# Will this change to a Trainium2 kernel pass its check?

The kernel runs 3 model parts in a row (vith, minicpm2, bitnet) on the 8 cores of one Trainium2 chip. It is written with Tile and Bass and kept as a source tree under src/, which a build step joins into one file. The check builds it, runs it in the instruction-level simulator with the race detector on, and compares the outputs with a reference. The source before the change passes.

## The change

~~~diff
--- a/src/bitnet/plan.py
+++ b/src/bitnet/plan.py
@@ -45,7 +45,7 @@
     ("b_out", (SEQS, OUT_COLS), BF16, "b_mlp", "end"),
     ("b_outall", (SEQS, CORES, OUT_COLS), BF16, "b_mlp", "end"),
 ]
-SPLITS = {"b_kraw": 6, "b_v": 6, "b_wo": 5, "b_wgate": 5, "b_wup": 5, "b_wdown": 8}
+SPLITS = {"b_kraw": 6, "b_v": 6, "b_wo": 5, "b_wgate": 5, "b_wup": 5, "b_wdown": 4}
 def _tiles(name, p=128):
     return lambda k: k.ins[name][:, :].rearrange("(t p) m -> p t m", p=p)
 def _part(lo, hi):
@@ -64,7 +64,7 @@
     Load("b_wo", _tiles("bitnet_w_o"), "b_qkv", cut=5),
     Load("b_wgate", _tiles("bitnet_w_gate"), "b_attn", lambda t: t[:, :, 0:HIDDEN], cut=5),
     Load("b_wup", _tiles("bitnet_w_up"), "b_oproj", lambda t: t[:, :, 0:HIDDEN], cut=5),
-    Load("b_wdown", lambda k: _tiles("bitnet_w_down", HID)(k)[0:96], "b_mlp", lambda t: t[0:96], cut=8),
-    *[Load("b_wdown", lambda k, i=i: _tiles("bitnet_w_down", HID)(k)[96:HID, 4 * i : 4 * i + 4], "b_mlp", lambda t: t[96:HID], piece=i) for i in range(8)],
+    Load("b_wdown", lambda k: _tiles("bitnet_w_down", HID)(k)[0:96], "b_mlp", lambda t: t[0:96], cut=4),
+    *[Load("b_wdown", lambda k, i=i: _tiles("bitnet_w_down", HID)(k)[96:HID, 8 * i : 8 * i + 8], "b_mlp", lambda t: t[96:HID], piece=i) for i in range(4)],
 ]
 
--- a/src/common/stream.py
+++ b/src/common/stream.py
@@ -1,6 +1,6 @@
 from src.common.arena import Split
 from src.common.section import section
-RING = 4
+RING = 5
 APART = 3
 class Load:
     def __init__(self, name, src, stage, view=lambda t: t[:], cut=1, piece=0):
--- a/src/schedule.py
+++ b/src/schedule.py
@@ -65,14 +65,14 @@
     qkv_b, attn = m_qkv.cut(k, B), m_attention.cut(k, (A, B), gap=2)
     weave(k, "m_rowsv0", v_output.turn(k, V0, (2, 3, 4)), (warm(k, 5, 3, 1), 0, 1))
     weave(k, "m_qkva", m_qkv.cut(k, A, m_qkv.WIDE).steps(), (m_norms.keep_input(k, A), 3, 1), (qkv_b.steps(1), 4, 1), (stream.beside(2, 2), 5, 1))
-    weave(k, "m_attna", attn.steps(6), (stream.beside(4, 2), 0, 1), (qkv_b.steps(), 0, 1), (warm(k, 2, 6, 1), 0, 1))
+    weave(k, "m_attna", attn.steps(6), (stream.beside(4, 2), 0, 1), (qkv_b.steps(), 0, 1))
     weave(k, "m_oproja", m_oproj.run(k, A), (attn.steps(1), 3, 1))
     m_oproj.share(k, A)
-    weave(k, "m_firstc", _v1_to_m(k), (attn.steps(2), 0, 2), (m_norms.keep_input(k, B), 3, 1), (warm(k, 0, 4, 1), 0, 1))
+    weave(k, "m_firstc", _v1_to_m(k), (attn.steps(2), 0, 2), (m_norms.keep_input(k, B), 3, 1))
     m_norms.share(k, C)
-    weave(k, "m_norm2a", m_norms.second(k, A), (stream.beside(2, 2), 0, 1), (attn.steps(2), 0, 1), (m_norms.keep_input(k, C), 2, 1), (warm(k, 0, 4, 1), 0, 1))
+    weave(k, "m_norm2a", m_norms.second(k, A), (stream.beside(2, 2), 0, 1), (attn.steps(2), 0, 1), (m_norms.keep_input(k, C), 2, 1))
     m_norms.share(k, A)
-    weave(k, "m_attnb", attn.steps(), (warm(k, 0, 3, 1), 0, 1))
+    weave(k, "m_attnb", attn.steps(), (warm(k, 0, 3, 3), 0, 1))
     weave(k, "m_gatea", m_mlp.gate_up(k, A, every=12).steps(), (stream.on_act(2), 0, 1), (stream.beside(5), 0, 1))
     weave(k, "m_downa", m_mlp.down(k, A))
     m_oproj.share(k, A)
@@ -84,7 +84,7 @@
     weave(k, "b_first", _a_to_bitnet(k), (warm(k, 0, 2, 2), 0, 1))
     b_norms.share(k)
     attn = m_attention.cut(k, (C,))
-    weave(k, "m_attnc0", attn.steps(4), (m_norms.second(k, B, bank=1), 0, 1), (m_output.turn(k, A, (2, 2)), 1, 1), (warm(k, 0, 4, 1), 0, 1))
+    weave(k, "m_attnc0", attn.steps(4), (m_norms.second(k, B, bank=1), 0, 1), (m_output.turn(k, A, (2, 2)), 1, 1), (warm(k, 0, 2, 2), 3, 1))
     m_norms.share(k, B)
     return attn
 def _a_to_bitnet(k):
@@ -104,7 +104,7 @@
     k.stage = "b_attn"
     weave(k, "b_padgate", b_mlp.pad(k, "b_wgate"))
     weave(k, "b_rope", b_rope.run(k), (stream.beside(3, 3), 0, 1), (warm(k, 3, 2, 1), 0, 1))
-    weave(k, "b_scores", b_scores.run(k, banks.B_KEYS, banks.B_ROWS, banks.B_BACK), (stream.beside(1), 0, 1), (gate_b.steps(2), 0, 1))
+    weave(k, "b_scores", b_scores.run(k, banks.B_KEYS, banks.B_ROWS, banks.B_BACK), (gate_b.steps(2), 0, 1))
     b_scores.share(k)
     k.stage = "b_oproj"
     weave(k, "b_padup", b_mlp.pad(k, "b_wup"))
@@ -119,10 +119,10 @@
     b_norms.share(k)
     m_oproj.share(k, B)
     gate_c = m_mlp.gate_up(k, C, every=12, tables=False)
-    weave(k, "m_gatec0", gate_c.steps(4))
+    weave(k, "m_gatec0", gate_c.steps(4), (stream.beside(3, 3), 3, 1))
     k.stage = "b_mlp"
-    weave(k, "b_gate", b_mlp.gate(k), (stream.beside(12, 6), 0, 1))
-    weave(k, "b_up", b_mlp.up(k), (stream.beside(8, 4), 0, 1))
+    weave(k, "b_gate", b_mlp.gate(k), (stream.beside(7, 4), 0, 1))
+    weave(k, "b_up", b_mlp.up(k), (stream.beside(3, 3), 0, 1))
     v_output.to_dram(k)
     b_mlp.share(k)
     weave(k, "m_finb", m_output.finish(k, B))
~~~

## Review

The change raises RING from 4 to 5, halves the pieces of b_wdown, moves beside steps and drops warm steps. How does RING in the stream module limit the loads in flight, and on which engine and semaphore are they issued?

~~~text
$ cat -n src/common/stream.py | sed -n '1,80p'
1	from src.common.arena import Split
2	from src.common.section import section
3	RING = 4
4	APART = 3
5	class Load:
6	    def __init__(self, name, src, stage, view=lambda t: t[:], cut=1, piece=0):
7	        self.name, self.src, self.stage, self.view, self.cut, self.piece = name, src, stage, view, cut, piece
8	    def pieces(self):
9	        return [(self, i) for i in range(self.cut)]
10	    def operands(self, k, i):
11	        buffer, src = k.sb[self.name], self.src(k)
12	        if isinstance(buffer, Split):
13	            dst = self.view(buffer.pieces[self.piece + i])
14	            return dst, src if self.cut == 1 else src[:, i * dst.shape[1] : (i + 1) * dst.shape[1]], (self.name, self.piece + i)
15	        dst = self.view(buffer)
16	        if self.cut == 1:
17	            return dst, src, self.name
18	        n = dst.shape[1]
19	        lo, hi = i * n // self.cut, (i + 1) * n // self.cut
20	        return dst[:, lo:hi], src[:, lo:hi], self.name
21	class Stream:
22	    def __init__(self, k, loads, apart, stages):
23	        self.k, self.stages, self.apart = k, stages, list(apart)
24	        self.queue = [piece for load in loads for piece in load.pieces()]
25	        self.issued, self.counts = 0, {}
26	        self.ring = [k.tc.alloc_semaphore(f"load{i}") for i in range(RING)]
27	        self.sems = [k.tc.alloc_semaphore(f"apart{i}") for i in range(APART)]
28	    def _issue(self):
29	        k, (load, i) = self.k, self.queue.pop(0)
30	        assert self.stages.index(load.stage) <= self.stages.index(k.stage), f"{load.name} is not due in {k.stage}"
31	        if self.counts.get("section") is not k.done:
32	            self.counts = {"section": k.done}
33	        slot = self.issued % RING
34	        sem, before = self.ring[slot], self.counts.get(slot, 0)
35	        if before:
36	            k.nc.sync.wait_ge(sem, before)
37	        dst, src, thing = load.operands(k, i)
38	        k.nc.sync.dma_start(dst, src).then_inc(sem, 16)
39	        self.counts[slot] = before + 16
40	        k.done.setdefault((sem, before + 16), []).extend(t[:] for t in k.sb.tensors(thing))
41	        self.issued += 1
42	    def on_act(self, count):
43	        k = self.k
44	        for sem in self.sems[:count]:
45	            load = self.apart.pop(0)
46	            assert load.cut == 1 and self.stages.index(load.stage) <= self.stages.index(k.stage), load.name
47	            dst, src, thing = load.operands(k, 0)
48	            k.nc.scalar.dma_start(dst, src).then_inc(sem, 16)
49	            k.done.setdefault((sem, 16), []).extend(t[:] for t in k.sb.tensors(thing))
50	            yield
51	    def now(self, count):
52	        for _ in range(count):
53	            with section(self.k, f"load_{self.issued}"):
54	                self._issue()
55	    def beside(self, count, each=1, behind="pe"):
56	        k = self.k
57	        line = getattr(k, behind)
58	        while not line.count:
59	            yield
60	        while count > 0:
61	            k.nc.sync.wait_ge(line.sem, line.count)
62	            for _ in range(min(each, count)):
63	                self._issue()
64	            count -= each
65	            yield
~~~

stream.py lines 31 to 40 answer it: RING semaphores are used in rotation on nc.sync, and a slot's earlier count is waited on before reuse; counts restart with each k.done. Now the plan is needed: which tiles, stages and lifetimes does src/bitnet/plan.py give to b_wdown and to the other loads?

~~~text
$ cat -n src/bitnet/plan.py | sed -n '1,75p'
1	from src.bitnet.config import COLS, DIM, HALF, HEADS, HID, HIDDEN, HID_TILES, KV, KV_COLS, MINE, OUT_COLS, PAIRS, PAST, Q_COLS, QKV, SEQS, TILES, WIDE, WIDTH
2	from src.common.hw import BF16, CORES, F32, MESH
3	from src.common.stream import Load
4	SHARDS = {
5	    **{f"bitnet_w_{n}": (None, MESH) for n in ("q", "k", "v", "o", "gate", "up", "down")},
6	    "bitnet_k_past": (MESH, None, None, None),
7	    "bitnet_v_past": (MESH, None, None, None),
8	}
9	ENTRIES = [
10	    ("b_kraw", (128, PAIRS, DIM), BF16, "v_qkv", "v_mlp"),
11	    ("b_kt", (128, PAIRS, PAST), BF16, "v_attn", "b_attn"),
12	    ("b_v", (128, PAIRS, DIM), BF16, "m_ab", "b_attn"),
13	    ("b_wqkv", (128, TILES, QKV), BF16, "m_ab", "b_qkv"),
14	    ("b_wo", (128, TILES, OUT_COLS), BF16, "b_qkv", "b_oproj"),
15	    ("b_wgate", (128, TILES, WIDE), BF16, "b_attn", "tail"),
16	    ("b_wup", (128, TILES, WIDE), BF16, "b_oproj", "tail"),
17	    ("b_wdown", (HID, CORES * HID_TILES, OUT_COLS), BF16, "b_mlp", "end"),
18	    ("b_trig", (128, 2), BF16, "start", "v_qkv"),
19	    ("b_sgn", (128, 2), F32, "start", "v_qkv"),
20	    ("b_rot", (128, 128), BF16, "start", "b_attn"),
21	    ("b_x", (128, TILES, MINE), F32, "m_c", "tail"),
22	    ("b_h", (128, TILES, MINE), BF16, "m_c", "tail"),
23	    ("b_hall", (128, CORES, TILES * MINE), BF16, "m_ab", "tail"),
24	    ("b_ht", (128, TILES, SEQS), BF16, "b_qkv", "b_oproj"),
25	    ("b_xtok", (MINE, WIDTH), BF16, "m_c", "b_attn"),
26	    ("b_xs", (SEQS, OUT_COLS), BF16, "m_ab", "tail"),
27	    ("b_x1s", (SEQS, OUT_COLS), F32, "b_oproj", "end"),
28	    ("b_qkv", (SEQS, QKV), BF16, "b_qkv", "b_attn"),
29	    ("b_mine", (MINE, CORES * QKV), BF16, "m_c", "b_mlp"),
30	    ("b_t", (128, QKV * CORES // DIM, MINE), BF16, "b_attn", "b_attn"),
31	    ("b_q", (128, HEADS, MINE), BF16, "b_attn", "b_attn"),
32	    ("b_k", (128, KV, MINE), F32, "b_attn", "b_attn"),
33	    ("b_prod", (128, COLS), F32, "b_attn", "b_attn"),
34	    ("b_st", (128, COLS), F32, "b_attn", "b_attn"),
35	    ("b_p", (HALF, 2, PAST + 2), BF16, "b_attn", "b_attn"),
36	    ("b_stat", (HALF, 8), F32, "b_attn", "b_attn"),
37	    ("b_pt", (128, COLS), BF16, "b_attn", "b_attn"),
38	    ("b_pn", (1, COLS), BF16, "b_attn", "b_attn"),
39	    ("b_mnew", (128, COLS), F32, "b_attn", "b_attn"),
40	    ("b_mix", (128, HEADS, MINE), BF16, "b_attn", "b_oproj"),
41	    ("b_y", (SEQS, OUT_COLS), BF16, "b_oproj", "b_oproj"),
42	    ("b_relu", (HID, HID_TILES * SEQS), F32, "b_mlp", "tail"),
43	    ("b_hidt", (HID, HID_TILES * SEQS), BF16, "b_mlp", "end"),
44	    ("b_hidall", (HID, CORES, HID_TILES * SEQS), BF16, "b_mlp", "end"),
45	    ("b_out", (SEQS, OUT_COLS), BF16, "b_mlp", "end"),
46	    ("b_outall", (SEQS, CORES, OUT_COLS), BF16, "b_mlp", "end"),
47	]
48	SPLITS = {"b_kraw": 6, "b_v": 6, "b_wo": 5, "b_wgate": 5, "b_wup": 5, "b_wdown": 8}
49	def _tiles(name, p=128):
50	    return lambda k: k.ins[name][:, :].rearrange("(t p) m -> p t m", p=p)
51	def _part(lo, hi):
52	    return lambda t: t[:, :, lo:hi]
53	def _pairs(name):
54	    return lambda k: k.ins[name][:, :, :, :].rearrange("b h s e -> s (b h) e")
55	KV_END = Q_COLS + KV_COLS
56	KEYS = [Load("b_kraw", _pairs("bitnet_k_past"), "v_qkv", cut=6)]
57	APART = [
58	    Load("b_wqkv", _tiles("bitnet_w_k"), "m_ab", _part(Q_COLS, KV_END)),
59	    Load("b_wqkv", _tiles("bitnet_w_v"), "m_ab", _part(KV_END, QKV)),
60	]
61	LOADS = [
62	    Load("b_wqkv", _tiles("bitnet_w_q"), "m_ab", _part(0, Q_COLS), cut=5),
63	    Load("b_v", _pairs("bitnet_v_past"), "m_ab", cut=6),
64	    Load("b_wo", _tiles("bitnet_w_o"), "b_qkv", cut=5),
65	    Load("b_wgate", _tiles("bitnet_w_gate"), "b_attn", lambda t: t[:, :, 0:HIDDEN], cut=5),
66	    Load("b_wup", _tiles("bitnet_w_up"), "b_oproj", lambda t: t[:, :, 0:HIDDEN], cut=5),
67	    Load("b_wdown", lambda k: _tiles("bitnet_w_down", HID)(k)[0:96], "b_mlp", lambda t: t[0:96], cut=8),
68	    *[Load("b_wdown", lambda k, i=i: _tiles("bitnet_w_down", HID)(k)[96:HID, 4 * i : 4 * i + 4], "b_mlp", lambda t: t[96:HID], piece=i) for i in range(8)],
69	]
~~~

stream.py lines 55 to 65 show that beside waits on a line's count and then issues. The order of weaves is needed: what does src/schedule.py run, in which stage, and how many loads are issued?

~~~text
$ cat -n src/schedule.py | sed -n '1,80p'
1	from src.bitnet import cache as b_cache, down as b_down, mlp as b_mlp, norms as b_norms, oproj as b_oproj, qkv as b_qkv, rope as b_rope, scores as b_scores, tables as b_tables
2	from src.common import banks, consts, vectors
3	from src.common.matmul import by, warm
4	from src.common.parts import A, B, C, V0, V1
5	from src.common.section import weave
6	from src.minicpm2 import attention as m_attention, mlp as m_mlp, norms as m_norms, oproj as m_oproj, output as m_output, qkv as m_qkv, tables as m_tables
7	from src.vith import attention as v_attention, embed, mlp as v_mlp, norms as v_norms, oproj as v_oproj, output as v_output, qkv as v_qkv
8	STAGES = ["start", "v_qkv", "v_attn", "v_mlp", "m_ab", "m_c", "b_qkv", "b_attn", "b_oproj", "b_mlp", "tail", "end"]
9	def _start(k, stream):
10	    embed.load(k)
11	    embed.load_vectors(k)
12	    weave(k, "clear", vectors.clear(k), (v_qkv.clear(k), 0, 1))
13	    consts.build(k)
14	    stream.now(3)
15	    vectors.load(k)
16	    weave(k, "embed", embed.turn(k))
17	    for half in (V0, V1):
18	        weave(k, f"v_first{half.name}", v_norms.first(k, half), (warm(k, 4, 2, 3), 0, 1))
19	        v_norms.share(k, half)
20	    m_tables.load(k, k.nc.sync)
21	    b_tables.load(k, k.nc.sync)
22	    m_tables.build(k)
23	    weave(k, "warm_start", warm(k, 4, 1, 5))
24	    weave(k, "vectors", vectors.turn(k, 3))
25	    for half in (V0, V1):
26	        weave(k, f"v_bias{half.name}", v_norms.add_bias(k, half, "vith_b_o"))
27	    weave(k, "warm_first", warm(k, 4, 1, 13))
28	def _vith(k, stream):
29	    k.stage = "v_qkv"
30	    weave(k, "v_qkv0", v_qkv.run(k, V0, "vqk"), (stream.beside(6), 0, 1))
31	    weave(k, "v_kv1", v_qkv.run(k, V1, "vk"), (stream.on_act(3), 1, 1), (stream.beside(4), 0, 1), (m_tables.turn(k, banks.TURNS), 0, 1), (b_tables.build(k), 1, 1))
32	    k.stage = "v_attn"
33	    ready = {}
34	    attn = v_attention.cut(k, ready)
35	    q1, oproj0 = v_qkv.run(k, V1, "q", ready, every=5, late=True), v_oproj.run(k, V0, (*banks.PRODUCTS, banks.SUM), lambda: attn.count(("taken", 3)))
36	    weave(k, "v_attn", attn.steps(), (q1, 0, 1), (stream.beside(7), 0, 1), (warm(k, banks.SUM, 3, 1), 4, 1), (by(5, oproj0), 7, 1), (warm(k, 5, 3, 1), 7, 1))
37	    v_oproj.share(k, V0)
38	    weave(k, "v_oproj1", v_oproj.run(k, V1, banks=banks.HIGH), (warm(k, banks.SUM, 5, 1), 0, 2))
39	    v_oproj.share(k, V1)
40	    keys = [(lo, min(60, lo + 8), (0, 1, 3, 4)[i % 4], i % 2 == 0) for i, lo in enumerate(range(0, 60, 8))]
41	    weave(k, "v_keys0", b_cache.turns(k, keys[:3]))
42	    weave(k, "v_norm0", v_norms.second(k, V0), (warm(k, 5, 3, 2), 0, 1))
43	    v_norms.share(k, V0)
44	    weave(k, "v_norm1", v_norms.second(k, V1), (b_cache.turns(k, keys[3:5]), 1, 1), (warm(k, 5, 3, 2), 0, 1), (m_mlp.clear(k), 3, 1), (m_attention.clear(k), 3, 1))
45	    v_norms.share(k, V1)
46	    weave(k, "v_keys1", b_cache.turns(k, keys[5:]), (warm(k, 5, 1, 2), 2, 1))
47	    k.stage = "v_mlp"
48	    weave(k, "v_up0", v_mlp.up(k, V0), (stream.beside(4), 1, 1))
49	    weave(k, "v_down0", v_mlp.down(k, V0), (stream.beside(3), 0, 1))
50	    v_oproj.share(k, V0)
51	    weave(k, "v_up1", v_mlp.up(k, V1, banks=banks.HIGH[:2]))
52	    weave(k, "v_down1", v_mlp.down(k, V1, every=5), (stream.beside(2, 2), 0, 1), (_v0_to_m(k), 1, 1))
53	    m_norms.share(k, A)
54	    m_norms.share(k, B)
55	    v_oproj.share(k, V1)
56	def _v0_to_m(k):
57	    yield from v_output.finish(k, V0)
58	    for part in (A, B):
59	        yield from m_norms.first(k, part, k.dve.count)
60	def _v1_to_m(k):
61	    yield from v_output.finish(k, V1)
62	    yield from m_norms.first(k, C, k.dve.count)
63	def _minicpm2(k, stream):
64	    k.stage = "m_ab"
65	    qkv_b, attn = m_qkv.cut(k, B), m_attention.cut(k, (A, B), gap=2)
66	    weave(k, "m_rowsv0", v_output.turn(k, V0, (2, 3, 4)), (warm(k, 5, 3, 1), 0, 1))
67	    weave(k, "m_qkva", m_qkv.cut(k, A, m_qkv.WIDE).steps(), (m_norms.keep_input(k, A), 3, 1), (qkv_b.steps(1), 4, 1), (stream.beside(2, 2), 5, 1))
68	    weave(k, "m_attna", attn.steps(6), (stream.beside(4, 2), 0, 1), (qkv_b.steps(), 0, 1), (warm(k, 2, 6, 1), 0, 1))
69	    weave(k, "m_oproja", m_oproj.run(k, A), (attn.steps(1), 3, 1))
70	    m_oproj.share(k, A)
71	    weave(k, "m_firstc", _v1_to_m(k), (attn.steps(2), 0, 2), (m_norms.keep_input(k, B), 3, 1), (warm(k, 0, 4, 1), 0, 1))
72	    m_norms.share(k, C)
73	    weave(k, "m_norm2a", m_norms.second(k, A), (stream.beside(2, 2), 0, 1), (attn.steps(2), 0, 1), (m_norms.keep_input(k, C), 2, 1), (warm(k, 0, 4, 1), 0, 1))
74	    m_norms.share(k, A)
75	    weave(k, "m_attnb", attn.steps(), (warm(k, 0, 3, 1), 0, 1))
76	    weave(k, "m_gatea", m_mlp.gate_up(k, A, every=12).steps(), (stream.on_act(2), 0, 1), (stream.beside(5), 0, 1))
77	    weave(k, "m_downa", m_mlp.down(k, A))
78	    m_oproj.share(k, A)
79	    weave(k, "m_oprojb", m_oproj.run(k, B, banks=banks.HIGH))
80	    m_oproj.share(k, B)
~~~

plan.py line 67 stages b_wdown at b_mlp; schedule.py shows the stages up to line 80. What order of sections, stages and loads follows in schedule.py?

~~~text
$ cat -n src/schedule.py | sed -n '80,159p'
80	    m_oproj.share(k, B)
81	    v_output.store(k, V0)
82	    weave(k, "m_qkvc", m_qkv.cut(k, C).steps(), (v_output.turn(k, V1, (2, 2, 2)), 0, 1), (stream.beside(2, 2), 3, 1))
83	    k.stage = "m_c"
84	    weave(k, "b_first", _a_to_bitnet(k), (warm(k, 0, 2, 2), 0, 1))
85	    b_norms.share(k)
86	    attn = m_attention.cut(k, (C,))
87	    weave(k, "m_attnc0", attn.steps(4), (m_norms.second(k, B, bank=1), 0, 1), (m_output.turn(k, A, (2, 2)), 1, 1), (warm(k, 0, 4, 1), 0, 1))
88	    m_norms.share(k, B)
89	    return attn
90	def _a_to_bitnet(k):
91	    yield from m_output.finish(k, A)
92	    yield from b_norms.first(k, k.dve.count)
93	def _bitnet(k, stream, attn):
94	    k.stage = "b_qkv"
95	    weave(k, "b_qkv", b_qkv.run(k), (attn.steps(1), 2, 1), (stream.beside(4, 2, "dve"), 0, 1), (b_norms.keep_input(k), 0, 1))
96	    b_qkv.share(k)
97	    b_norms.slices(k)
98	    gate_b = m_mlp.gate_up(k, B, every=8, hold=True, banks=((0, 1), (3, 4)))
99	    weave(k, "m_attnc1", attn.steps(), (gate_b.steps(2), 0, 1))
100	    m_output.store(k, A)
101	    v_output.store(k, V1)
102	    weave(k, "m_oprojc", m_oproj.run(k, C, banks=(3, 4, 5)), (stream.beside(2), 1, 3))
103	    m_oproj.share(k, C)
104	    k.stage = "b_attn"
105	    weave(k, "b_padgate", b_mlp.pad(k, "b_wgate"))
106	    weave(k, "b_rope", b_rope.run(k), (stream.beside(3, 3), 0, 1), (warm(k, 3, 2, 1), 0, 1))
107	    weave(k, "b_scores", b_scores.run(k, banks.B_KEYS, banks.B_ROWS, banks.B_BACK), (stream.beside(1), 0, 1), (gate_b.steps(2), 0, 1))
108	    b_scores.share(k)
109	    k.stage = "b_oproj"
110	    weave(k, "b_padup", b_mlp.pad(k, "b_wup"))
111	    weave(k, "m_norm2c", m_norms.second(k, C), (gate_b.steps(2), 0, 1))
112	    m_norms.share(k, C)
113	    weave(k, "m_gateb0", gate_b.steps(3))
114	    weave(k, "b_oproj", b_oproj.run(k), (stream.beside(1, 1, "dve"), 0, 1))
115	    b_oproj.share(k)
116	    weave(k, "m_gateb1", gate_b.steps())
117	    weave(k, "m_downb", m_mlp.down(k, B, banks=banks.WIDE), (stream.beside(2, 2), 0, 1))
118	    weave(k, "b_norm2", b_norms.second(k), (warm(k, 5, 2, 2), 0, 1))
119	    b_norms.share(k)
120	    m_oproj.share(k, B)
121	    gate_c = m_mlp.gate_up(k, C, every=12, tables=False)
122	    weave(k, "m_gatec0", gate_c.steps(4))
123	    k.stage = "b_mlp"
124	    weave(k, "b_gate", b_mlp.gate(k), (stream.beside(12, 6), 0, 1))
125	    weave(k, "b_up", b_mlp.up(k), (stream.beside(8, 4), 0, 1))
126	    v_output.to_dram(k)
127	    b_mlp.share(k)
128	    weave(k, "m_finb", m_output.finish(k, B))
129	    weave(k, "m_rowsb", m_output.turn(k, B, (2, 7)))
130	    m_output.store(k, B)
131	    k.stage = "tail"
132	    m_output.to_dram(k, A, B)
133	    weave(k, "m_gatec1", gate_c.steps())
134	    for chunk in (0, 1):
135	        weave(k, f"m_downc{chunk}", m_mlp.down(k, C, banks=(0, 1, 3), chunk=chunk))
136	        m_oproj.share(k, C, chunk)
137	    weave(k, "b_down", b_down.run(k))
138	    b_down.store(k)
139	    for chunk in (0, 1):
140	        weave(k, f"m_finc{chunk}", m_output.finish(k, C, chunk=chunk))
141	        weave(k, f"m_rowsc{chunk}", m_output.turn(k, C, banks.TURNS, chunk=chunk))
142	        m_output.store_last(k, C, chunk=chunk)
143	def run(k, stream):
144	    k.stage = "start"
145	    _start(k, stream)
146	    _vith(k, stream)
147	    _bitnet(k, stream, _minicpm2(k, stream))
~~~

schedule.py answers the order: after the change, b_wup and b_wdown loads stand in m_gatec0, b_gate and b_up. Hazards: ring count reset between sections, piece geometry of b_wdown. Where are finish, used, done and Stream defined or read in src, so the done protocol of the ring can be followed?

~~~text
$ grep -rnE 'def finish|def used|\.done\b|Stream\(|def bank|class Split|RING|SPLITS|alloc_semaphore|Lines\(' src
src/main.py:15:    arena = Arena(nc, consts.ENTRIES + vectors.ENTRIES + norm.ENTRIES + vith.ENTRIES + minicpm2.ENTRIES + bitnet.ENTRIES, vith.SPLITS | minicpm2.SPLITS | bitnet.SPLITS, STAGES)
src/main.py:20:        run(k, Stream(k, vith.LOADS + bitnet.KEYS + minicpm2.LOADS + bitnet.LOADS, minicpm2.APART + bitnet.APART, STAGES))
src/minicpm2/output.py:10:def finish(k, part, chunk=None):
src/minicpm2/plan.py:59:SPLITS = {"m_wgate": 4, "m_wup": 4, "m_wdown": 4, **{f"m_hid{p.name}": 2 for p in THIRDS}}
src/minicpm2/attention.py:43:    p, stat = [f"m_p{i}" for i in range(attention.RING)], [f"m_stat{i}" for i in range(attention.RING)]
src/common/section.py:5:        self.sem, self.count = tc.alloc_semaphore(name), 0
src/common/section.py:27:    k.done = {}
src/common/section.py:28:    with k.tc.tile_critical(name=name, done=k.done):
src/common/section.py:32:                k.done.setdefault((line.sem, line.count), [])
src/common/arena.py:40:class Split:
src/common/stream.py:3:RING = 4
src/common/stream.py:26:        self.ring = [k.tc.alloc_semaphore(f"load{i}") for i in range(RING)]
src/common/stream.py:27:        self.sems = [k.tc.alloc_semaphore(f"apart{i}") for i in range(APART)]
src/common/stream.py:31:        if self.counts.get("section") is not k.done:
src/common/stream.py:32:            self.counts = {"section": k.done}
src/common/stream.py:33:        slot = self.issued % RING
src/common/stream.py:40:        k.done.setdefault((sem, before + 16), []).extend(t[:] for t in k.sb.tensors(thing))
src/common/stream.py:49:            k.done.setdefault((sem, 16), []).extend(t[:] for t in k.sb.tensors(thing))
src/common/vectors.py:19:    rows, sp, landed = k.sb["vec_rows"], k.nc.sync, k.tc.alloc_semaphore("vectors")
src/common/attention.py:3:RING = 3
src/common/attention.py:16:        return unit, sb[p[u % RING]][0 : unit.rows, :], sb[stat[u % RING]][0 : unit.rows, :]
src/common/attention.py:26:        cut.mark(("peak", u), "dve", dve.reduce_max(st[:, 0:1], ps, axis=X, negate=True), bank, stat[u % RING])
src/common/attention.py:27:        cut.wait(act, ("peak", u), ("turn", u - RING))
src/common/attention.py:29:        cut.mark(("exp", u), "act", exp, bank, p[u % RING], stat[u % RING])
src/common/attention.py:33:        cut.mark(("sum", u), "dve", dve.reciprocal(st[:, 2:3], st[:, 1:2]), stat[u % RING])
src/common/attention.py:35:        cut.mark(("norm", u), "dve", dve.tensor_scalar(w[:, 0 : unit.keys], w[:, 0 : unit.keys], st[:, 2:3], None, op0=ALU.mult), stat[u % RING], p[u % RING])
src/common/attention.py:40:        cut.mark(("turn", u), "pe", tr, banks.TURNS[u % 2], p[u % RING], "ident")
src/common/kernel.py:7:        self.lines = Lines(tc)
src/common/kernel.py:9:    def bank(self, i, rows, cols, row0=0, col0=0):
src/common/kernel.py:11:    def bank16(self, i, rows, cols, row0=0, col0=0):
src/common/kernel.py:14:    def finish(self, **used):
src/common/kernel.py:19:    def used(self, line, count, *things):
src/common/kernel.py:20:        self.done.setdefault((line.sem, count), []).extend(x[:] for t in things for x in self.sb.tensors(t))
src/vith/output.py:6:def finish(k, part):
src/vith/plan.py:43:SPLITS = {"v_wup": 5, "v_wdown": 5, "v_hid0": HID_TILES, "v_hid1": HID_TILES}
src/vith/attention.py:32:    p, stat = [f"v_p{i}" for i in range(attention.RING)], [f"v_stat{i}" for i in range(attention.RING)]
src/bitnet/plan.py:48:SPLITS = {"b_kraw": 6, "b_v": 6, "b_wo": 5, "b_wgate": 5, "b_wup": 5, "b_wdown": 8}
~~~

The grep lists one queue in main.py line 20, the ring in stream.py, and Split in arena.py, with kernel.py line 20 filling done per tensor. How does arena.py place pieces of a Split, and could fewer pieces of b_wdown move or overlap other tiles?

~~~text
$ cat -n src/common/arena.py | sed -n '1,80p'
1	from concourse import mybir
2	from src.common.hw import BF16, F32
3	ALIGN = 64
4	SPARE = 1024
5	def bytes_of(shape, dtype):
6	    n = mybir.dt.size(dtype)
7	    for d in shape[1:]:
8	        n *= d
9	    return -(-n // ALIGN) * ALIGN
10	def lay(entries, stages, base, limit):
11	    spans = {}
12	    for order, (name, shape, dtype, first, last) in enumerate(entries):
13	        a, b = stages.index(first), stages.index(last)
14	        assert a <= b and name not in spans, name
15	        spans[name] = (bytes_of(shape, dtype), a, b, order)
16	    orders = (
17	        lambda size, a, b, order: (-(b - a) * size, order),
18	        lambda size, a, b, order: (a - b, -size, order),
19	    )
20	    for turn in range(100):
21	        if turn % 50 == 0:
22	            queue = sorted(spans, key=lambda n: orders[turn // 50](*spans[n]))
23	        placed, out = [], {}
24	        for name in queue:
25	            size, a, b, _ = spans[name]
26	            at = base
27	            for lo, hi in sorted((lo, hi) for lo, hi, c, d in placed if not (d < a or b < c)):
28	                if lo - at >= size:
29	                    break
30	                at = max(at, hi)
31	            if at + size > limit:
32	                break
33	            placed.append((at, at + size, a, b))
34	            out[name] = at
35	        else:
36	            return out, max(hi for _, hi, _, _ in placed)
37	        queue.remove(name)
38	        queue.insert(max(0, len(out) // 2), name)
39	    raise AssertionError(f"{name}: no room for {size} bytes")
40	class Split:
41	    def __init__(self, pieces):
42	        self.pieces, self.per = pieces, pieces[0].shape[1]
43	    def __getitem__(self, index):
44	        rows, tiles, cols = index
45	        if isinstance(tiles, int):
46	            return self.pieces[tiles // self.per][rows, tiles % self.per, cols]
47	        piece, lo = divmod(tiles.start, self.per)
48	        assert tiles.stop - tiles.start + lo <= self.per, "within a piece"
49	        return self.pieces[piece][rows, lo : lo + tiles.stop - tiles.start, cols]
50	class Arena:
51	    def __init__(self, nc, entries, splits, stages):
52	        base = -(-nc.sbuf_base // ALIGN) * ALIGN
53	        at, top = lay(entries, stages, base, nc.sbuf_usable_end - SPARE)
54	        self.slab = nc.alloc_sbuf_tensor("arena", [128, (top - nc.sbuf_base) // 2], BF16)
55	        self.sb, self.name_of = {}, {}
56	        for name, shape, dtype, _, _ in entries:
57	            n = splits.get(name)
58	            if n is None:
59	                pieces = [nc.alloc_sbuf_tensor_at(name, list(shape), dtype, offset=at[name])]
60	                self.sb[name] = pieces[0]
61	            else:
62	                each = [shape[0], shape[1] // n, *shape[2:]]
63	                size = bytes_of(shape, dtype) // n
64	                assert n * each[1] == shape[1] and size == bytes_of(each, dtype), name
65	                pieces = [nc.alloc_sbuf_tensor_at(f"{name}_{i}", each, dtype, offset=at[name] + i * size) for i in range(n)]
66	                self.sb[name] = Split(pieces)
67	            self.name_of |= {t.name: name for t in pieces}
68	        self.banks = [nc.alloc_psum_tensor(f"bank{i}", [128, 512], F32) for i in range(8)]
69	    def __getitem__(self, name):
70	        return self.sb[name]
71	    def tensors(self, thing):
72	        if isinstance(thing, int):
73	            return [self.banks[thing]]
74	        if isinstance(thing, tuple):
75	            return [self.sb[thing[0]].pieces[thing[1]]]
76	        buffer = self.sb[thing]
77	        return buffer.pieces if isinstance(buffer, Split) else [buffer]
~~~

arena.py lines 10 to 39 place whole entries and lines 62 to 65 split them in place, so offsets stay. New hazard: b_gate now loads main and tail rows of b_wdown piece 0 together. section.py line 28 hands k.done to tile_critical. Which pages of docs describe the done map and the entries for one tensor?

~~~text
$ grep -rnE 'done=|`done`|done map|alloc_semaphore|[Cc]ritical.*(clear|reset|zero)|(clear|reset).*[Cc]ritical' docs
(library or docs, not printed)
~~~

The grep pointed to docs/trainium-docs/programming-models/02-tile.md, lines 118 to 173, where sections with a done map are described, including tiles under several keys and the drains. Which exact rules there decide the ring's count, its reset and the tiles listed twice?

~~~text
$ cat -n docs/trainium-docs/programming-models/02-tile.md | sed -n '116,176p'
(library or docs, not printed)
~~~

02-tile.md lines 147 and 157 show a tile under several keys ends when all are reached and listed counts carry over sections. A new hazard: beside loops while k.pe.count is zero. Does gate_up mark PE within its four steps in m_gatec0?

~~~text
$ cat -n src/minicpm2/mlp.py | sed -n '1,80p'
1	from src.common import partial
2	from src.common.banks import PRODUCTS
3	from src.common.cut import Cut
4	from src.common.hw import ALU, FN, LN_EXP
5	from src.minicpm2 import oproj
6	from src.minicpm2.config import HID_STARTS, HID_TILES, TILES
7	def gate_up(k, part, every=None, tables=True, hold=False, banks=(PRODUCTS, PRODUCTS)):
8	    nc, sb, n = k.nc, k.sb, part.name
9	    h = sb[f"m_hall{n}"][:].rearrange("p r (t n) -> p r t n", n=part.width)
10	    each = 2
11	    size, gate = each * part.count, sb["m_gate"][:, 0 : each * part.count]
12	    def product(cut, m, name, bank):
13	        ps = k.bank(bank, 128, size)
14	        cut.wait(nc.tensor, ("bank", bank))
15	        used = set()
16	        for i, at in enumerate(HID_STARTS[m : m + each]):
17	            for t in range(TILES):
18	                used.add((name, t // sb[name].per))
19	                mm = nc.tensor.matmul(ps[:, i * part.count : (i + 1) * part.count], lhsT=sb[name][:, t, at : at + 128], rhs=h[:, :, t, :], start=t == 0, stop=t == TILES - 1)
20	                issued = i * TILES + t + 1
21	                if issued == each * TILES or (every and issued % every == 0):
22	                    cut.mark((name, m), "pe", mm, bank, f"m_hall{n}", *used)
23	                    used.clear()
24	                if every and issued % every == 0:
25	                    yield
26	        if not every or issued % every:
27	            yield
28	        return ps
29	    def body(cut):
30	        for m in range(0, HID_TILES, each):
31	            b0, b1 = banks[m // each]
32	            ps = yield from product(cut, m, "m_wgate", b0)
33	            ups = (yield from product(cut, m, "m_wup", b1)) if hold and m == 0 else None
34	            if m == 0:
35	                nc.scalar.preload_act_table_set("silu_and_others")
36	            cut.wait(nc.scalar, ("m_wgate", m), ("multiplied", m - each))
37	            cut.mark(("bank", b0), "act", nc.scalar.activation(gate, ps, FN.Silu), b0, "m_gate")
38	            cut.marks["gated", m] = cut.marks["bank", b0]
39	            if tables and m + each == HID_TILES:
40	                nc.scalar.preload_act_table_set(LN_EXP)
41	            ps = ups if ups is not None else (yield from product(cut, m, "m_wup", b1))
42	            out = sb[f"m_hid{n}"][:, m : m + each, :].rearrange("p t n -> p (t n)")
43	            cut.wait(nc.vector, ("gated", m), ("m_wup", m))
44	            cut.mark(("multiplied", m), "dve", nc.vector.tensor_tensor(out, gate, ps, op=ALU.mult), b1, "m_gate", (f"m_hid{n}", m // each))
45	            cut.marks["bank", b1] = cut.marks["multiplied", m]
46	    return Cut(k, body)
47	def clear(k):
48	    k.dve.mark(k.nc.vector.memset(k.sb["m_wdown"][0:32, HID_TILES - 1, :], 0.0))
49	    k.dve.mark(k.nc.vector.memset(k.sb["m_wo2"][64:128, :], 0.0))
50	    k.finish(dve=[("m_wdown", HID_TILES - 1), "m_wo2"])
51	    yield
52	def down(k, part, every=None, banks=PRODUCTS, chunk=None):
53	    sb, n = k.sb, part.name
54	    yield from partial.project(
55	        k, part, oproj.sums(k, part, chunk),
56	        lambda s, m: sb["m_wdown"][:, s, m * 128 : (m + 1) * 128], lambda s: sb[f"m_hid{n}"][:, s, :],
57	        HID_TILES, banks, ["m_wdown", f"m_hid{n}"], every,
58	    )
~~~

mlp.py lines 21 to 25 mark PE before each yield, so beside in m_gatec0 finds a count. Which code outside plan.py names b_wdown, its pieces or its piece count?

~~~text
$ grep -rnE 'b_wdown|b_wup|CORES \* HID_TILES|HID_TILES =|^HID =|OUT_COLS =|HIDDEN =|^TILES =|WIDE =' src
src/minicpm2/config.py:3:TILES = WIDTH // 128
src/minicpm2/config.py:7:HIDDEN = 480
src/minicpm2/config.py:9:HID_TILES = 4
src/minicpm2/qkv.py:7:WIDE = (3, 4, 5, 6, 7, 3, 4)
src/schedule.py:110:    weave(k, "b_padup", b_mlp.pad(k, "b_wup"))
src/common/norm.py:4:WIDE = 12 * 32
src/common/banks.py:2:WIDE = (0, 1, 3, 4)
src/vith/config.py:3:TILES = WIDTH // 128
src/vith/config.py:7:HIDDEN = 640
src/vith/config.py:8:HID_TILES = HIDDEN // 128
src/bitnet/down.py:9:    steps = CORES * HID_TILES
src/bitnet/down.py:12:        mm = nc.tensor.matmul(ps, lhsT=hid[:, t, :], rhs=sb["b_wdown"][:, t, :], start=t == 0, stop=t == steps - 1)
src/bitnet/down.py:15:    k.finish(pe=[B_DOWN, "b_hidall", "b_wdown"], dve=[B_DOWN, "b_x1s", "b_out"])
src/bitnet/config.py:3:TILES = WIDTH // 128
src/bitnet/config.py:18:OUT_COLS = 320
src/bitnet/config.py:19:HID = 108
src/bitnet/config.py:20:HID_TILES = 4
src/bitnet/config.py:21:HIDDEN = HID * HID_TILES
src/bitnet/config.py:22:WIDE = 464
src/bitnet/mlp.py:34:    ps, v = yield from _product(k, B_UP, "b_wup")
src/bitnet/mlp.py:37:    k.finish(pe=[B_UP, "b_hall", "b_wup"], dve=[B_UP, "b_relu", "b_hidt"])
src/bitnet/plan.py:16:    ("b_wup", (128, TILES, WIDE), BF16, "b_oproj", "tail"),
src/bitnet/plan.py:17:    ("b_wdown", (HID, CORES * HID_TILES, OUT_COLS), BF16, "b_mlp", "end"),
src/bitnet/plan.py:48:SPLITS = {"b_kraw": 6, "b_v": 6, "b_wo": 5, "b_wgate": 5, "b_wup": 5, "b_wdown": 8}
src/bitnet/plan.py:66:    Load("b_wup", _tiles("bitnet_w_up"), "b_oproj", lambda t: t[:, :, 0:HIDDEN], cut=5),
src/bitnet/plan.py:67:    Load("b_wdown", lambda k: _tiles("bitnet_w_down", HID)(k)[0:96], "b_mlp", lambda t: t[0:96], cut=8),
src/bitnet/plan.py:68:    *[Load("b_wdown", lambda k, i=i: _tiles("bitnet_w_down", HID)(k)[96:HID, 4 * i : 4 * i + 4], "b_mlp", lambda t: t[96:HID], piece=i) for i in range(8)],
~~~

down.py line 12 indexes b_wdown by tile through Split, and the shape is 108 by 32 tiles by 320, so four pieces of eight fit. How many loads of minicpm2 precede bitnet's, and what lifetimes give lines 36 to 78 of its plan.py for part C's m_hall and m_hid, against b_wup from b_oproj?

~~~text
$ cat -n src/minicpm2/plan.py | sed -n '34,78p'
34	    ("rows0", (32, WIDTH), BF16, "m_ab", "end"),
35	    ("rows1", (32, WIDTH), BF16, "m_ab", "end"),
36	    ("rows2", (32, WIDTH // 2), BF16, "tail", "end"),
37	    ("m_gate", (128, 512), F32, "m_ab", "tail"),
38	]
39	_LIVES = {
40	    "a": (("m_ab", "m_ab"), "m_ab", ("m_ab", "m_ab"), "m_c"),
41	    "b": (("m_ab", "m_ab"), "m_ab", ("b_qkv", "b_oproj"), "b_mlp"),
42	    "c": (("m_c", "b_qkv"), "b_qkv", ("b_oproj", "tail"), "tail"),
43	}
44	for _p in THIRDS:
45	    _n, _w = _p.name, _p.width
46	    _attn, _oproj, _mlp, _out = _LIVES[_n]
47	    ENTRIES += [
48	        (f"m_x{_n}", (128, TILES, _w), F32, "m_ab", _out),
49	        (f"m_h{_n}", (128, TILES, _w), BF16, "m_ab" if _n == "c" else "v_mlp", _mlp[0]),
50	        (f"m_hall{_n}", (128, CORES, TILES * _w), BF16, "v_mlp", _mlp[1]),
51	        (f"m_pt{_n}", (128, HEADS, max(PART_TILES[_n]) + 1, _p.count), BF16, *_attn),
52	        (f"m_mix01{_n}", (128, _p.count), BF16, _attn[0], _oproj),
53	        (f"m_mix2{_n}", (128, _p.count), BF16, "v_attn", _oproj),
54	        *[(f"m_part{_n}{i}", (128, CORES, len(t) * _w), BF16, _oproj, _out) for i, t in enumerate(CHUNKS[_n])],
55	        *[(f"m_rs{_n}{i}", (128, CORES, len(t) * _w), BF16, {"a": "v_mlp", "b": "v_mlp", "c": "m_c"}[_n], _out) for i, t in enumerate(CHUNKS[_n])],
56	        (f"m_hid{_n}", (128, HID_TILES, _p.count), BF16, *_mlp),
57	        (f"m_y{_n}", (128, TILES, _w), BF16, "b_mlp" if _n == "b" else _out, "end"),
58	    ]
59	SPLITS = {"m_wgate": 4, "m_wup": 4, "m_wdown": 4, **{f"m_hid{p.name}": 2 for p in THIRDS}}
60	def _tiles(name, p=128, cols=slice(None)):
61	    return lambda k: k.ins[name][:, cols].rearrange("(t p) m -> p t m", p=p)
62	def _part(lo, hi):
63	    return lambda t: t[:, :, lo:hi]
64	APART = [
65	    Load("m_wqkv", _tiles("minicpm2_w_k"), "v_qkv", _part(128, 192)),
66	    Load("m_wqkv", _tiles("minicpm2_w_q", cols=slice(128, 192)), "v_qkv", _part(192, 256)),
67	    Load("m_wqkv", _tiles("minicpm2_w_v"), "v_qkv", _part(256, 320)),
68	]
69	LOADS = [
70	    Load("m_wqkv", _tiles("minicpm2_w_q", cols=slice(0, 128)), "v_qkv", _part(0, 128)),
71	    Load("m_wo01", lambda k: k.ins["minicpm2_w_o"][0:128, :], "v_attn"),
72	    Load("m_wo2", lambda k: k.ins["minicpm2_w_o"][128:192, :], "v_attn", lambda t: t[0:64, :]),
73	    Load("m_wgate", _tiles("minicpm2_w_gate"), "v_attn", cut=4),
74	    Load("m_wup", _tiles("minicpm2_w_up"), "v_attn", cut=4),
75	    Load("m_wdown", lambda k: k.ins["minicpm2_w_down"][0:384, :].rearrange("(t p) m -> p t m", p=128), "v_attn", cut=3),
76	    Load("m_wdown", lambda k: k.ins["minicpm2_w_down"][384:480, :], "v_attn", lambda t: t[32:128, 0, :], piece=3),
77	]
~~~

plan.py line 42 gives part C's mlp tiles b_oproj to tail and line 50 its m_hall to tail, so arena.py keeps them off b_wup. Lines 70 to 76 make 15 pieces. How many pieces does vith/plan.py queue, to close the load count?

~~~text
$ grep -rnE 'Load\(|SPLITS|APART|LOADS|cut=' src/vith/plan.py
43:SPLITS = {"v_wup": 5, "v_wdown": 5, "v_hid0": HID_TILES, "v_hid1": HID_TILES}
48:LOADS = [
49:    Load("v_wv", _perm("vith_w_v"), "start"),
50:    Load("v_wq", _perm("vith_w_q"), "start"),
51:    Load("v_wk", _perm("vith_w_k"), "start"),
52:    Load("v_wo", _rows("vith_w_o", DIM), "start", lambda t: t[0:DIM]),
53:    Load("v_wup", _rows("vith_w_up"), "start", cut=5),
54:    Load("v_wdown", _rows("vith_w_down"), "start", cut=5),
~~~

vith/plan.py has 14 pieces; with 6 keys, 15 and 34 for bitnet that is 69, matching the new issues in schedule.py. No hazard found has a firing line; the supply of one more semaphore stays unread. Does the check confirm that the changed kernel passes?

## Verdict

1. The change makes b_wdown four pieces, RING 5, moves loads and drops warms.
2. Load count: vith 14, keys 6, minicpm2 15, bitnet 34 make 69. Issues in schedule.py are 29 to v_down1, 15 to m_qkvc, 9 to b_rope, then 1, 2, 3, 7, 3: also 69. So m_gatec0 issues b_wup 0 to 2 (stage b_oproj is due); b_gate issues b_wup 3 and 4, four main b_wdown pieces and tail 0; b_up issues tails 1 to 3. Each of these loads is issued in a section before its reader's.
3. Piece geometry: 32 tiles in four pieces of 8 (arena.py 62 to 65); down.py 12 indexes by tile. Offsets are unchanged.
4. Piece 0 gets two loads in b_gate: rows 0 to 95 and 96 to 107 do not meet, and 02-tile.md 147 waits for all keys.
5. Ring: stream.py 35 and 36 wait before reuse within a section; by 02-tile.md 157 an increment of a listed semaphore is held until the count of the section before is complete.
6. beside needs a PE mark: mlp.py 21 to 25 gives it in m_gatec0.
7. Weightiest was b_wup early in m_gatec0: minicpm2/plan.py 37, 42 and 50 overlap its life, so arena.py keeps them apart. Still open: semaphore supply, likely harmless.

Forecast: passes.

## The check

~~~text
tile_stack_vith_minicpm2_bitnet.py: 50 modules, 1900 lines
Relative error of output 0 in the simulator: 3.357e-03
Relative error of output 1 in the simulator: 3.805e-03
Relative error of output 2 in the simulator: 6.495e-03
1 passed
~~~

## What the pass rests on

The changed kernel passed, with relative errors of 3.357e-03, 3.805e-03 and 6.495e-03, as the verdict said. The change newly puts both loads of b_wdown piece 0 in b_gate. Does the pass rest on the second entry in done, the one for the tail rows 96 to 107?

stream.py line 40 lists each loaded piece under its ring value. b_gate now loads main rows and tail 0 of b_wdown piece 0, so this piece has two keys, and b_down must wait for both. Issue 65 (59 issues before b_gate, six ahead in it) takes slot 0 at value 32; b_up's three tails take slots 1 to 3, so no later load waits on slot 0. Without the tail's listing, b_down's PE reads of piece 0 likely lose their order behind this DMA, and the race detector should report a data race.

~~~diff
--- a/src/common/stream.py
+++ b/src/common/stream.py
@@ -37,7 +37,7 @@
         dst, src, thing = load.operands(k, i)
         k.nc.sync.dma_start(dst, src).then_inc(sem, 16)
         self.counts[slot] = before + 16
-        k.done.setdefault((sem, before + 16), []).extend(t[:] for t in k.sb.tensors(thing))
+        k.done.setdefault((sem, before + 16), []).extend(t[:] for t in k.sb.tensors(thing) if thing != ("b_wdown", 0) or load.cut > 1)
         self.issued += 1
     def on_act(self, count):
         k = self.k
~~~

Data race: the race detector should stop with a RaceCondition on b_wdown_0, between the sync DMA that writes tail rows 96 to 107 in b_gate and a PE matmul read in b_down.

~~~text
tile_stack_vith_minicpm2_bitnet.py: 50 modules, 1900 lines
E   concourse.bass_interp.WorkerRaceCondition: Worker process crashed during simulation: 4 (exit code 1), 5 (exit code 1)
E   Worker 4 raised bass_rust.RaceCondition: Single-core race (core 3)
E   READ(timed_kernel/b_wdown_0_282) without proper synchronization with prior op WRITE(timed_kernel/b_wdown_0_282) that updates load0 to 224, but this READ only waited on load0 >= 208. The prior op is SDMA packets on HWDGE queue of SP (qSPDynamicHW) engines 0,1,2,3,4,5,6,7,8,9,10,11 (#86 on engine 0).
E   Prior Instruction I-3875 :  SP DMACopy wait:S[load0]>=208 out=[dt.bfloat16@timed_kernel/b_wdown_0_282_set+245760:[[2560, 12], [320, 8], [1, 320]]] in=[dt.bfloat16@bitnet_w_down_set+30720:[[320, 12], [34560, 8], [1, 320]]] queue=qSPDynamicHW mode=Copy oob_is_err=True cce_op=AluOpType.bypass single_packet=False ant_dge_precooked=True  update:S[load0]+=16 layer=timed_kernel
E   Current Instruction I-4203 :  PE Matmult wait:S[DMAHOSTGEN0_88]>=144 out=[dt.float32@bank7_set:[[512, 96], [1, 320]]] in=[dt.bfloat16@timed_kernel/b_wdown_0_282_set:[[2560, 108], [1, 320]], dt.bfloat16@timed_kernel/b_hidall_312_set:[[3072, 108], [1, 96]]] start_tensor_calc=True stop_tensor_calc=False tile_size=(128, 128) tile_position=(0, 0)  layer=timed_kernel
E   Prior WRITE AP: PhysicalAccessPattern(ap=[[2560, 12], [320, 8], [1, 320]], offset=245760, dtype=dt.bfloat16, dynamic_ap_info=None, memref='timed_kernel/b_wdown_0_282', memsetref='timed_kernel/b_wdown_0_282_set', shape_register=None, bass_ap=None)
E   Current READ AP: PhysicalAccessPattern(ap=[[2560, 108], [1, 320]], offset=0, dtype=dt.bfloat16, dynamic_ap_info=None, memref='timed_kernel/b_wdown_0_282', memsetref='timed_kernel/b_wdown_0_282_set', shape_register=None, bass_ap=None)
E   Shadow view of prior WRITE:2481
E   Shadow view of current READ:2504
E   Prior Instruction Traceback:
E     File "test_sim_stack_vith_minicpm2_bitnet.py", line 1161, in test_tile_stack_vith_minicpm2_bitnet
E       _rtest()
E     File "test_sim_stack_vith_minicpm2_bitnet.py", line 867, in test_tile_stack_vith_minicpm2_bitnet
E       _ret = tile_stack_vith_minicpm2_bitnet_kernel(tc, ins, outs)
E     File "src/main.py:20, in tile_stack_vith_minicpm2_bitnet_kernel
E       schedule__run(k, common_stream__Stream(k, vith_plan__LOADS + bitnet_plan__KEYS + minicpm2_plan__LOADS + bitnet_plan__LOADS, minicpm2_plan__APART + bitnet_plan__APART, schedule__STAGES))
E     File "src/schedule.py:147, in schedule__run
E       schedule___bitnet(k, stream, schedule___minicpm2(k, stream))
E     File "src/schedule.py:124, in schedule___bitnet
E       common_section__weave(k, "b_gate", bitnet_mlp__gate(k), (stream.beside(7, 4), 0, 1))
E     File "src/common/section.py:38, in common_section__weave
E       next(stage, None)
E     File "src/common/stream.py:63, in beside
E       self._issue()
E     File "src/common/stream.py:38, in _issue
E       k.nc.sync.dma_start(dst, src).then_inc(sem, 16)
E   Current Instruction Traceback:
E     File "test_sim_stack_vith_minicpm2_bitnet.py", line 1161, in test_tile_stack_vith_minicpm2_bitnet
E       _rtest()
E     File "test_sim_stack_vith_minicpm2_bitnet.py", line 867, in test_tile_stack_vith_minicpm2_bitnet
E       _ret = tile_stack_vith_minicpm2_bitnet_kernel(tc, ins, outs)
E     File "src/main.py:20, in tile_stack_vith_minicpm2_bitnet_kernel
E       schedule__run(k, common_stream__Stream(k, vith_plan__LOADS + bitnet_plan__KEYS + minicpm2_plan__LOADS + bitnet_plan__LOADS, minicpm2_plan__APART + bitnet_plan__APART, schedule__STAGES))
E     File "src/schedule.py:147, in schedule__run
E       schedule___bitnet(k, stream, schedule___minicpm2(k, stream))
E     File "src/schedule.py:137, in schedule___bitnet
E       common_section__weave(k, "b_down", bitnet_down__run(k))
E     File "src/common/section.py:35, in common_section__weave
E       for i, _ in enumerate(main):
E     File "src/bitnet/down.py:12, in bitnet_down__run
E       mm = nc.tensor.matmul(ps, lhsT=hid[:, t, :], rhs=sb["b_wdown"][:, t, :], start=t == 0, stop=t == steps - 1)
E   caused by RuntimeError: in instruction I-4203: OpDebugInfo(OpDebugInfoData { op_name: None, tensorizer_id: None, filename: Some("tile_stack_vith_minicpm2_bitnet.py"), lineno: Some(387), bass_funcname: Some("bitnet_down__run"), kernel_name: Some("test_tile_stack_vith_minicpm2_bitnet:timed_kernel"), 
E   (The other workers' errors are in this exception's `raised`, and on stderr.)
1 failed
~~~

## Why

In the changed kernel, `_issue` in src/common/stream.py lists the tensors of each ring load in `k.done` under its semaphore and value. b_gate issues both the main rows and tail rows 96 to 107 of b_wdown piece 0, so two keys name that piece. With the piece taken from the tail's key alone, the race detector reported a RaceCondition on b_wdown_0: for the PE matmul at src/bitnet/down.py line 12 it found a wait only on load0 >= 208, while the tail's DMA on the SP queue raises load0 to 224. That run isolates this listing; no run separates the effects of RING = 5, the moved loads or the dropped warm steps.

In these runs, the kernel held with every ring load's tensor listed at that load's own value, and failed when one such listing was missing.

Read before the verdict: src/common/stream.py:1-80, src/bitnet/plan.py:1-75, src/schedule.py:1-80, src/schedule.py:80-159, src/common/arena.py:1-80, docs/trainium-docs/programming-models/02-tile.md:116-176, src/minicpm2/mlp.py:1-80, src/minicpm2/plan.py:34-78.
